# Will this change to a Trainium2 kernel pass its check?

The kernel runs 3 model parts in a row (aimv2, helium, llama1b) on the 8 cores of one Trainium2 chip. It is written with Tile and Bass and kept as a source tree under src/, which a build step joins into one file. The check builds it, runs it in the instruction-level simulator with the race detector on, and compares the outputs with a reference. The source before the change passes.

## The change

~~~diff
--- a/src/common/consts.py
+++ b/src/common/consts.py
@@ -1,5 +1,5 @@
 from src.common import arena
-from src.common.types import ALU, BF16, F32, P
+from src.common.types import ALU, BF16, F32, P, X
 NEG = -(2.0**100)
 STAT = (2.0**-8, 2.0**-10, 2.0**-11)
 PLACES = {
@@ -8,7 +8,9 @@
     "causal": ([P, P], BF16),
     "swap": ([P, P], BF16),
     "pick": ([P, 16], BF16),
-    "own_key": ([64, 16], BF16),
+    "own_key": ([P, 16], BF16),
+    "groups": ([P, 16], BF16),
+    "means": ([P, 16], BF16),
     "select": ([P, 2, 2, 4], BF16),
     "stat": ([P, 4], BF16),
     "zeros": ([P, P], BF16),
@@ -30,8 +32,14 @@
     k.give(k.dve.add(nc.vector.memset(c.blank[:], 0.0)), "blank")
     n = k.dve.add(nc.vector.memset(c.ones[:], 1.0))
     k.pool.wait(n)
-    k.pool.add(nc.gpsimd.affine_select(c.ident[:], c.ones[:], [[-1, P]], ALU.is_equal, 0.0, base=0, channel_multiplier=1))
+    made = k.pool.add(nc.gpsimd.affine_select(c.ident[:], c.ones[:], [[-1, P]], ALU.is_equal, 0.0, base=0, channel_multiplier=1))
     k.pool.add(nc.gpsimd.memset(c.exponent[:], -0.5))
+    k.dve.wait(made)
+    with nc.allow_low_precision(reason="each sum has one term that is not 0"):
+        k.dve.add(nc.vector.tensor_reduce(c.groups[:], c.ident[:].rearrange("p (g b) -> p b g", g=4)[:, 0:16, :], axis=X, op=ALU.add))
+        n = k.dve.add(nc.vector.tensor_reduce(c.means[:], c.ident[:].rearrange("p (i b) -> p b i", b=16), axis=X, op=ALU.add))
+    k.dve.wait(n)
+    k.dve.add(nc.vector.tensor_scalar(c.means[:], c.means[:], STAT[2], None, ALU.mult))
 def rest(k):
     nc, c = k.nc, k.consts
     g = nc.gpsimd
@@ -47,7 +55,8 @@
     k.pool.add(g.affine_select(c.pick[:], c.ones[:, 0:16], [[-2, 16]], ALU.is_equal, 0.0, base=-1, channel_multiplier=1))
     src = c.ones[:, 0:16].rearrange("p (s i q) -> p s i q", s=2, i=2)
     k.pool.add(g.affine_select(c.select[:], src, [[-1, 2], [-2, 2], [-32, 4]], ALU.is_equal, 0.0, base=0, channel_multiplier=1))
-    n = k.pool.add(g.affine_select(c.own_key[:], c.zeros[0:64, 0:16], [[-4, 16]], ALU.is_ge, NEG, base=0, channel_multiplier=1))
+    own, quarters = (x.rearrange("p (g q) -> p g q", g=4) for x in (c.own_key[:], c.zeros[:, 0:16]))
+    n = k.pool.add(g.affine_select(own, quarters, [[-32, 4], [-4, 4]], ALU.is_ge, NEG, base=0, channel_multiplier=1))
     k.pool.wait(n)
-    k.pool.add(g.affine_select(c.own_key[:], c.own_key[:], [[4, 16]], ALU.is_ge, NEG, base=3, channel_multiplier=-1))
+    k.pool.add(g.affine_select(own, own, [[32, 4], [4, 4]], ALU.is_ge, NEG, base=3, channel_multiplier=-1))
 
--- a/src/llama1b/config.py
+++ b/src/llama1b/config.py
@@ -5,6 +5,7 @@
 QUARTERS = 4
 COLUMNS = (HEADS + 2) * HEAD
 ROWS = SEQS * HEADS
+GROUPS, GROUP = 4, 32
 OUT = 256
 EPS = 1e-06
 SCALE = 0.125
--- a/src/llama1b/enter.py
+++ b/src/llama1b/enter.py
@@ -1,4 +1,4 @@
-from src.common import norms
+from src.common import consts, norms
 from src.common.arena import LLAMA1B
 from src.common.types import ALU, CORES, P
 from src.llama1b.config import EPS, GAIN, KT, SEQS, STAT
@@ -19,14 +19,29 @@
     k.exchange.gather(c.xR[:], c.xs[:], "R p j c -> S p R j c")
 def gain(k, c):
     columns = k.consts.gains2[:, GAIN : GAIN + KT].rearrange("p (j r) -> p r j", j=2).unsqueeze(3).to_broadcast([P, CORES, 2, SEQS])
-    out = c.xg[:].rearrange("p (r j) b -> p r j b", j=2)
+    out = c.xg[:].rearrange("p (r j) b -> p r j b", j=2)[:, :, :, 0:SEQS]
+    k.take(k.dve, "llama tables")
     c.at["gained"] = k.dve.add(k.nc.vector.tensor_tensor(out, c.xR[:], columns, ALU.mult))
     k.dve.over(c.xg)
     x = c.xR[:].rearrange("p r j c -> p (r j) c")
     c.at["squared"] = k.dve.add(k.nc.vector.tensor_tensor(c.sq[:], x, x, ALU.mult))
     k.dve.over(c.xR, c.sq)
 def sums(k, c):
-    c.at["summed"] = norms.sums(k, BANK, c.sq, STAT, c.at["squared"])
+    bank = k.bank[BANK]
+    k.take(k.pe, BANK)
+    k.pe.wait(c.at["squared"])
+    squares = c.sq[:].rearrange("p j b -> p (j b)")
+    c.at["summed"] = k.pe.add(k.nc.tensor.matmul(bank[:, 0 : KT * SEQS], k.consts.ones[:], squares, start=True, stop=True))
+    k.pe.over(c.sq, bank)
 def roots(k, c):
-    c.at["rooted"] = norms.root(k, BANK, c.mean, c.r, EPS, c.at["summed"])
+    bank = k.bank[BANK]
+    own = k.consts.means[:].unsqueeze(1).to_broadcast([P, KT, SEQS])
+    k.dve.wait(c.at["summed"])
+    squares = bank[:, 0 : KT * SEQS].rearrange("p (j b) -> p j b", j=KT)
+    n = k.dve.add(k.nc.vector.scalar_tensor_tensor(c.sq[:], squares, EPS / KT / consts.STAT[STAT], own, ALU.add, ALU.mult, accum_out=c.mean[:]))
+    k.give(n, BANK)
+    k.dve.over(bank, c.sq)
+    k.pool.wait(n)
+    c.at["rooted"] = k.pool.add(norms.inverse_root(k, c.r[:], c.mean[:]))
+    k.pool.over(c.mean, c.r)
 
--- a/src/llama1b/loads.py
+++ b/src/llama1b/loads.py
@@ -14,7 +14,7 @@
     ins = k.ins
     loads = [(c.wkv, c.wkv[:, :, i, :, :].rearrange("p r j c -> p r (j c)"), pairs(ins[f"llama1b_w_{name}"][:, :])) for i, name in enumerate("kv")]
     for raw, name in ((c.cosn, "cos"), (c.sinn, "sin")):
-        loads.append((raw, raw[:], ins[f"llama1b_{name}"][0:1, :].to_broadcast([SEQS, 32])))
+        loads.append((raw, raw[:], ins[f"llama1b_{name}"][0:1, :].to_broadcast([P, 32])))
     k.stream.load("load_llama1b", loads, after=after)
 def load_back(k, c, after):
     src = k.ins["llama1b_w_o"][:, :].rearrange("(k p) c -> p k c", p=P)
--- a/src/llama1b/mix.py
+++ b/src/llama1b/mix.py
@@ -1,23 +1,25 @@
 from src.common.arena import LLAMA1B, wide
 from src.common.types import P
-from src.llama1b.config import HEAD, HEADS, PAST, QUARTERS, ROWS, SEQS, TILES
+from src.llama1b.config import GROUPS, HEAD, HEADS, PAST, QUARTERS, SEQS, TILES
 BANK, MIX = LLAMA1B.chain, LLAMA1B.values
 def turn(k, c):
     nc, pe, dve = k.nc, k.pe, k.dve
     bank, ident = k.bank[BANK], k.consts.ident
     k.take(pe, BANK)
     pe.wait(c.at["weighed"])
-    past = wide(bank)[:, 0 : TILES * ROWS].rearrange("p (t c) -> p t c", t=TILES)
-    own = wide(bank)[0:SEQS, TILES * ROWS : (TILES + 1) * ROWS]
+    past = wide(bank)[:, 0 : TILES * P].rearrange("p (t g x) -> p t g x", t=TILES, g=GROUPS)
+    own = wide(bank)[0:SEQS, TILES * P : (TILES + 1) * P].rearrange("b (g x) -> b g x", g=GROUPS)
     for t in range(TILES):
-        nc.tensor.transpose(past[:, t, :], c.weights[:, t * P : (t + 1) * P], ident[0:ROWS, 0:ROWS])
-    n = pe.add(nc.tensor.transpose(own, c.weights[:, PAST:], ident[0:ROWS, 0:ROWS]))
+        nc.tensor.transpose(wide(bank)[:, t * P : (t + 1) * P], c.weights[:, t * P : (t + 1) * P], ident[:])
+    n = pe.add(nc.tensor.transpose(wide(bank)[0:SEQS, TILES * P : (TILES + 1) * P], c.weights[:, PAST:], ident[:]))
     pe.over(c.weights)
     dve.wait(n)
     k.take(dve, "llama tables")
     blocks = c.ownT[:].rearrange("b g (q x) -> b g q x", q=4)[:, :, :, 0:HEADS]
-    dve.add(nc.vector.tensor_copy(blocks, own.rearrange("b (g q h) -> b g q h", g=QUARTERS, q=4)))
-    c.at["weights turned"] = k.give(dve.add(nc.vector.tensor_copy(c.weightsT[:], past)), BANK)
+    used = 4 * HEADS
+    dve.add(nc.vector.tensor_copy(blocks, own[:, :, 0:used].rearrange("b g (q h) -> b g q h", q=4)))
+    dst = c.weightsT[:].rearrange("p t (g x) -> p t g x", g=GROUPS)
+    c.at["weights turned"] = k.give(dve.add(nc.vector.tensor_copy(dst, past[:, :, :, 0:used])), BANK)
     dve.over(bank, c.ownT, c.weightsT)
 def values(k, c):
     nc, pe, act = k.nc, k.pe, k.act
--- a/src/llama1b/plan.py
+++ b/src/llama1b/plan.py
@@ -1,7 +1,7 @@
 from src.common import arena
 from src.common.places import Places, per
 from src.common.types import BF16, CORES, F32, P
-from src.llama1b.config import HEAD, HEADS, KT, OUT, PAIRS, PAST, QUARTERS, ROWS, SEQS, TILES
+from src.llama1b.config import GROUP, HEAD, HEADS, KT, OUT, PAIRS, PAST, QUARTERS, ROWS, SEQS, TILES
 CACHE = {
     **per(2, "kc", [P, SEQS // 2, TILES, HEAD], BF16),
     "keysT": ([P, PAIRS, PAST], BF16),
@@ -11,32 +11,33 @@
 FRONT_B = {"wkv": ([P, CORES, 2, 2, HEAD], BF16)}
 BACK = {"wo": ([P, KT, OUT], BF16)}
 EARLY = {
-    "cosn": ([SEQS, 32], BF16),
-    "sinn": ([SEQS, 32], BF16),
+    "cosn": ([P, 32], BF16),
+    "sinn": ([P, 32], BF16),
     "xs": ([P, 2, SEQS], BF16),
     "ownT": ([SEQS, QUARTERS, P], BF16),
     "mixq": ([P, QUARTERS, HEAD], BF16),
-    "trigr": ([SEQS, 2, 2, 32], F32),
+    "trigr": ([P, 2, 2, 32], F32),
 }
-TURN_A = {"turnA": ([SEQS, HEADS + 1, HEAD], F32), "vnew": ([SEQS, HEAD], BF16)}
-TURN_B = {"turnB": ([SEQS, HEADS + 1, HEAD], F32), "knew": ([P, SEQS], BF16)}
-TURNED = {"turned": ([SEQS, HEADS + 1, HEAD], BF16)}
+TURN_A = {"turnA": ([P, HEADS + 1, HEAD], F32), "vnew": ([SEQS, HEAD], BF16)}
+TURN_B = {"turnB": ([P, HEADS + 1, HEAD], F32), "knew": ([P, SEQS], BF16)}
+TURNED = {"turned": ([P, HEADS + 1, HEAD], BF16)}
 SPREAD = {
-    "spread": ([P, PAIRS * (ROWS + 8)], BF16),
-    "trig": ([SEQS, 2, 2, 32], F32),
+    "spread": ([P, PAIRS * GROUP], BF16),
+    "trig": ([P, 2, 2, 32], F32),
+    "vparts": ([P, HEAD], BF16),
 }
 TAIL = {
     "sq": ([P, KT, SEQS], BF16),
-    "xg": ([P, KT, SEQS], BF16),
-    "weights": ([ROWS, PAST + SEQS], BF16),
+    "xg": ([P, KT, GROUP], BF16),
+    "weights": ([P, PAST + SEQS], BF16),
     "weightsT": ([P, TILES, ROWS], BF16),
     "mixs": ([P, 2, SEQS], BF16),
     "ys": ([SEQS, OUT], BF16),
-    "mean": ([SEQS, 1], F32),
-    "r": ([SEQS, 1], F32),
-    "nmax": ([ROWS, 3], F32),
-    "rsum": ([ROWS, 3], F32),
-    "rinv": ([ROWS, 1], F32),
+    "mean": ([P, 1], F32),
+    "r": ([P, 1], F32),
+    "nmax": ([P, 3], F32),
+    "rsum": ([P, 3], F32),
+    "rinv": ([P, 1], F32),
 }
 RECEIVE = {"xR": ([P, CORES, 2, SEQS], BF16), "mixR": ([P, CORES, 2, SEQS], BF16), "yN": ([SEQS, CORES, OUT], BF16)}
 class Plan(Places):
--- a/src/llama1b/qkv.py
+++ b/src/llama1b/qkv.py
@@ -1,7 +1,6 @@
-from src.common import matmul
 from src.common.arena import LLAMA1B
-from src.common.types import ACT, ALU
-from src.llama1b.config import COLUMNS, HEAD, HEADS, KT, SEQS
+from src.common.types import ACT, ALU, P
+from src.llama1b.config import COLUMNS, GROUP, GROUPS, HEAD, HEADS, KT
 BANK = LLAMA1B.qkv
 N = HEADS + 1
 def tables(k, c):
@@ -11,35 +10,39 @@
         n = pool.add(g.tensor_scalar(c.trig[:, 1, i, :], c.sinn[:], sign, None, ALU.mult))
     c.at["trig"] = n
     pool.add(g.memset(c.ownT[:], 0.0))
+    pool.add(g.memset(c.xg[:], 0.0))
     k.give(pool.add(g.memset(c.spread[:], 0.0)), "llama tables")
-    pool.over(c.cosn, c.sinn, c.trig, c.spread, c.ownT)
+    pool.over(c.cosn, c.sinn, c.trig, c.spread, c.ownT, c.xg)
 def scale_tables(k, c):
     k.act.wait(c.at["rooted"], c.at["trig"])
     c.at["trigr"] = k.act.add(k.nc.scalar.activation(c.trigr[:], c.trig[:], ACT.Copy, scale=c.r[:]))
     k.act.over(c.r, c.trig, c.trigr)
 def products(k, c, part):
-    nc, bank, q = k.nc, k.bank[BANK][0:SEQS, :], HEADS * HEAD
+    nc, bank, q = k.nc, k.bank[BANK], HEADS * HEAD
     if part == 0:
         k.take(k.pe, BANK)
         k.pe.wait(c.at["gained"])
-    for i in range(part * KT // 2, (part + 1) * KT // 2):
-        nc.tensor.matmul(bank[:, 0:q], c.xg[:, i, :], c.wq[:, i, :], start=i == 0, stop=False)
-        inst = nc.tensor.matmul(bank[:, q:COLUMNS], c.xg[:, i, :], c.wkv[:, i // 2, :, i % 2, :], start=False, stop=i == KT - 1)
+    for first in range(part * KT // 2, (part + 1) * KT // 2, GROUPS):
+        for cols, weights in ((slice(0, q), lambda i: c.wq[:, i, :]), (slice(q, COLUMNS), lambda i: c.wkv[:, i // 2, :, i % 2, :])):
+            for g in range(GROUPS):
+                i, rows = first + g, slice(g * GROUP, (g + 1) * GROUP)
+                one = dict(start=i == g and cols.start == 0, stop=i >= KT - GROUPS and cols.start == q)
+                inst = nc.tensor.matmul(bank[rows, cols], c.xg[:, i, :], weights(i), **one)
     c.at["multiplied"] = k.pe.add(inst)
-    k.pe.over(c.xg, c.wq, c.wkv, k.bank[BANK])
+    k.pe.over(c.xg, c.wq, c.wkv, bank)
 def rotate(k, c):
-    nc, dve, bank = k.nc, k.dve, k.bank[BANK][0:SEQS, :]
+    nc, dve, bank = k.nc, k.dve, k.bank[BANK]
     heads = bank[:, 0 : N * HEAD].rearrange("b (h s e) -> b h s e", h=N, s=2)
-    cos = c.trigr[:, 0, :, :].unsqueeze(1).to_broadcast([SEQS, N, 2, 32])
+    cos = c.trigr[:, 0, :, :].unsqueeze(1).to_broadcast([P, N, 2, 32])
     turnA, turnB = (x[:].rearrange("b h (s e) -> b h s e", s=2) for x in (c.turnA, c.turnB))
     dve.wait(c.at["multiplied"], c.at["trigr"])
     dve.add(nc.vector.tensor_tensor(turnA, heads, cos, ALU.mult))
     for s in range(2):
-        sin = c.trigr[:, 1, s, :].unsqueeze(1).to_broadcast([SEQS, N, 32])
+        sin = c.trigr[:, 1, s, :].unsqueeze(1).to_broadcast([P, N, 32])
         n = dve.add(nc.vector.tensor_tensor(turnB[:, :, s, :], heads[:, :, 1 - s, :], sin, ALU.mult))
     dve.wait(n)
     c.at["rotated"] = dve.add(nc.vector.tensor_tensor(c.turned[:], c.turnA[:], c.turnB[:], ALU.add))
-    n = dve.add(nc.vector.tensor_scalar(c.vnew[:], bank[:, N * HEAD : COLUMNS], c.r[:], None, ALU.mult))
-    c.at["vnew"] = k.give(n, BANK)
-    dve.over(k.bank[BANK], c.r, c.trigr, c.vnew, c.turnA, c.turnB, c.turned)
+    n = dve.add(nc.vector.tensor_scalar(c.vparts[:], bank[:, N * HEAD : COLUMNS], c.r[:], None, ALU.mult))
+    c.at["vparts"] = k.give(n, BANK)
+    dve.over(k.bank[BANK], c.r, c.trigr, c.vparts, c.turnA, c.turnB, c.turned)
 
--- a/src/llama1b/scores.py
+++ b/src/llama1b/scores.py
@@ -1,59 +1,70 @@
 from src.common import softmax
-from src.common.arena import LLAMA1B, wide
+from src.common.arena import LLAMA1B
 from src.common.types import ACT, ALU
-from src.llama1b.config import HEAD, HEADS, PAIRS, PAST, ROWS, SCALE, SEQS
+from src.llama1b.config import GROUP, GROUPS, HEAD, HEADS, PAST, SCALE, SEQS
 TURN, PASTS, NEW = LLAMA1B.chain, LLAMA1B.past, LLAMA1B.chain
+V = (HEADS + 1) * SEQS
 def spread(k, c):
     nc, pe, act, dve = k.nc, k.pe, k.act, k.dve
-    bank, ident = k.bank[TURN], k.consts.ident
+    bank, groups = k.bank[TURN], k.consts.groups
     k.take(pe, TURN)
     pe.wait(c.at["rotated"])
-    out = wide(bank)[:, 0 : (HEADS + 1) * SEQS].rearrange("p (h b) -> p h b", h=HEADS + 1)
+    out = bank[:, 0:V].rearrange("p (h b) -> p h b", h=HEADS + 1)
     for h in range(HEADS + 1):
         for s in range(2):
-            inst = nc.tensor.transpose(out[s * HEAD : (s + 1) * HEAD, h, :], c.turned[:, h, :], ident[0:SEQS, 0:SEQS])
-    n = pe.add(inst)
-    pe.over(c.turned)
-    matrix = c.spread[:].rearrange("p (j c) -> p j c", j=PAIRS)
+            nc.tensor.matmul(out[s * HEAD : (s + 1) * HEAD, h, :], c.turned[:, h, :], groups[:], start=h == 0, stop=h == HEADS)
+    pe.wait(c.at["vparts"])
+    n = pe.add(nc.tensor.matmul(bank[0:SEQS, V : V + HEAD], groups[:], c.vparts[:], start=True, stop=True))
+    pe.over(c.turned, c.vparts)
+    matrix = c.spread[:].rearrange("p (g x) -> p g x", g=GROUPS)
     done = []
     for s, lane in enumerate((act, dve)):
         lane.wait(n)
         k.take(lane, "llama tables")
         rows = slice(s * HEAD, (s + 1) * HEAD)
-        dst, src = matrix[rows, :, 4 * s : 4 * s + HEADS], out[rows, 0:HEADS, s::2].rearrange("p h j -> p j h")
+        for u in range(2):
+            at = (GROUP + 8) * u + 4 * s
+            dst, src = matrix[rows, :, at : at + HEADS], out[rows, 0:HEADS, 2 * u + s :: 4].rearrange("p h g -> p g h")
+            if lane is act:
+                lane.add(nc.scalar.activation(dst, src, ACT.Copy, scale=SCALE))
+            else:
+                lane.add(nc.vector.tensor_scalar(dst, src, SCALE, None, ALU.mult))
+        copy = nc.scalar.copy if lane is act else nc.vector.tensor_copy
+        done.append(lane.add(copy(c.knew[rows, :], out[rows, HEADS, :])))
         if lane is act:
-            lane.add(nc.scalar.activation(dst, src, ACT.Copy, scale=SCALE))
-            done.append(lane.add(nc.scalar.copy(c.knew[rows, :], out[rows, HEADS, :])))
-        else:
-            lane.add(nc.vector.tensor_scalar(dst, src, SCALE, None, ALU.mult))
-            done.append(lane.add(nc.vector.tensor_copy(c.knew[rows, :], out[rows, HEADS, :])))
-        lane.over(bank, c.spread, c.knew)
+            done.append(lane.add(copy(c.vnew[:], bank[0:SEQS, V : V + HEAD])))
+            c.at["vnew"] = done[-1]
+        lane.over(bank, c.spread, c.knew, c.vnew)
     c.at["spread"] = k.give(tuple(done), TURN)
 def scores(k, c):
     nc, pe = k.nc, k.pe
     past, new, ident = k.bank[PASTS], k.bank[NEW], k.consts.ident
+    rows = lambda g: slice(g * GROUP, (g + 1) * GROUP)
+    stationary = lambda g, u: c.spread[:, (2 * g + u) * GROUP : (2 * g + u + 1) * GROUP]
     k.take(pe, PASTS, NEW)
     pe.wait(c.at["spread"], *(c.at[x] for x in c.at if x[0] == "keys"))
-    for j in range(PAIRS):
-        one = dict(start=j == 0, stop=j == PAIRS - 1)
-        inst = nc.tensor.matmul(past[0:ROWS, :], c.spread[:, j * ROWS : (j + 1) * ROWS], c.keysT[:, j, :], **one)
+    for u in range(2):
+        for g in range(GROUPS):
+            inst = nc.tensor.matmul(past[rows(g), :], stationary(g, u), c.keysT[:, 2 * g + u, :], start=u == 0, stop=u == 1)
     c.at["scored"] = pe.add(inst)
-    for j in range(PAIRS):
-        nc.tensor.matmul(new[0:ROWS, 0:SEQS], c.spread[:, j * ROWS : (j + 1) * ROWS], c.knew[:], start=j == 0, stop=False)
-    c.at["scored new"] = pe.add(nc.tensor.matmul(new[0:ROWS, 0:SEQS], ident[0:ROWS, 0:ROWS], k.consts.own_key[:], start=False, stop=True))
+    nc.tensor.matmul(new[:, 0:SEQS], ident[:], k.consts.own_key[:], start=True, stop=False)
+    for u in range(2):
+        for g in range(GROUPS):
+            inst = nc.tensor.matmul(new[rows(g), 0:SEQS], stationary(g, u), c.knew[:], start=False, stop=u == 1)
+    c.at["scored new"] = pe.add(inst)
     pe.over(c.spread, c.knew, c.keysT, past, new)
 def exponents(k, c):
     nc, act, dve = k.nc, k.act, k.dve
     past, new = k.bank[PASTS], k.bank[NEW]
     dve.wait(c.at["scored"])
-    dve.add(softmax.negated_max(nc, c.nmax[:, 0:1], past[0:ROWS, :]))
+    dve.add(softmax.negated_max(nc, c.nmax[:, 0:1], past[:]))
     dve.wait(c.at["scored new"])
-    n = dve.add(softmax.negated_max(nc, c.nmax[:, 1:2], new[0:ROWS, 0:SEQS]))
+    n = dve.add(softmax.negated_max(nc, c.nmax[:, 1:2], new[:, 0:SEQS]))
     dve.wait(n)
     n = dve.add(nc.vector.tensor_tensor(c.nmax[:, 2:3], c.nmax[:, 0:1], c.nmax[:, 1:2], ALU.min))
     act.wait(n)
-    act.add(softmax.exponents(nc, c.weights[:, 0:PAST], past[0:ROWS, :], c.nmax[:, 2:3], c.rsum[:, 0:1]))
-    n = act.add(softmax.exponents(nc, c.weights[:, PAST:], new[0:ROWS, 0:SEQS], c.nmax[:, 2:3], c.rsum[:, 1:2]))
+    act.add(softmax.exponents(nc, c.weights[:, 0:PAST], past[:], c.nmax[:, 2:3], c.rsum[:, 0:1]))
+    n = act.add(softmax.exponents(nc, c.weights[:, PAST:], new[:, 0:SEQS], c.nmax[:, 2:3], c.rsum[:, 1:2]))
     c.at["powered"] = k.give(n, PASTS, NEW)
     act.over(past, new, c.nmax, c.weights, c.rsum)
 def divide(k, c):
~~~

## Review

The diff changes llama1b tiles from SEQS or ROWS rows to P rows, adds vparts, groups and means, and moves waits. Which addresses does src/llama1b/plan.py give to each of these groups of tiles?

~~~text
$ cat -n src/llama1b/plan.py | sed -n '1,80p'
1	from src.common import arena
2	from src.common.places import Places, per
3	from src.common.types import BF16, CORES, F32, P
4	from src.llama1b.config import HEAD, HEADS, KT, OUT, PAIRS, PAST, QUARTERS, ROWS, SEQS, TILES
5	CACHE = {
6	    **per(2, "kc", [P, SEQS // 2, TILES, HEAD], BF16),
7	    "keysT": ([P, PAIRS, PAST], BF16),
8	    "vc": ([P, SEQS, TILES, HEAD], BF16),
9	}
10	FRONT_A = {"wq": ([P, KT, HEADS * HEAD], BF16)}
11	FRONT_B = {"wkv": ([P, CORES, 2, 2, HEAD], BF16)}
12	BACK = {"wo": ([P, KT, OUT], BF16)}
13	EARLY = {
14	    "cosn": ([SEQS, 32], BF16),
15	    "sinn": ([SEQS, 32], BF16),
16	    "xs": ([P, 2, SEQS], BF16),
17	    "ownT": ([SEQS, QUARTERS, P], BF16),
18	    "mixq": ([P, QUARTERS, HEAD], BF16),
19	    "trigr": ([SEQS, 2, 2, 32], F32),
20	}
21	TURN_A = {"turnA": ([SEQS, HEADS + 1, HEAD], F32), "vnew": ([SEQS, HEAD], BF16)}
22	TURN_B = {"turnB": ([SEQS, HEADS + 1, HEAD], F32), "knew": ([P, SEQS], BF16)}
23	TURNED = {"turned": ([SEQS, HEADS + 1, HEAD], BF16)}
24	SPREAD = {
25	    "spread": ([P, PAIRS * (ROWS + 8)], BF16),
26	    "trig": ([SEQS, 2, 2, 32], F32),
27	}
28	TAIL = {
29	    "sq": ([P, KT, SEQS], BF16),
30	    "xg": ([P, KT, SEQS], BF16),
31	    "weights": ([ROWS, PAST + SEQS], BF16),
32	    "weightsT": ([P, TILES, ROWS], BF16),
33	    "mixs": ([P, 2, SEQS], BF16),
34	    "ys": ([SEQS, OUT], BF16),
35	    "mean": ([SEQS, 1], F32),
36	    "r": ([SEQS, 1], F32),
37	    "nmax": ([ROWS, 3], F32),
38	    "rsum": ([ROWS, 3], F32),
39	    "rinv": ([ROWS, 1], F32),
40	}
41	RECEIVE = {"xR": ([P, CORES, 2, SEQS], BF16), "mixR": ([P, CORES, 2, SEQS], BF16), "yN": ([SEQS, CORES, OUT], BF16)}
42	class Plan(Places):
43	    def __init__(self, arena_, work_at, receive_at):
44	        super().__init__(arena_, "l_")
45	        self.at = {}
46	        self.lay(CACHE, arena.ENTRY, arena.ENTRY_END)
47	        self.lay(FRONT_A, arena.TWIN2, arena.TWIN2_END)
48	        self.lay(SPREAD, self.lay(FRONT_B, arena.WEIGHTS1, arena.WEIGHTS1 + 4 * arena.K), arena.WEIGHTS1 + 6 * arena.K)
49	        self.lay(BACK, arena.RECEIVE, arena.RECEIVE + 8 * arena.K)
50	        self.lay(EARLY, work_at, arena.WORK2_END)
51	        rows = arena.HIDDEN1
52	        self.lay(TURN_A, rows, rows + 1408)
53	        self.lay(TURN_B, rows + 2 * 1408, rows + 3 * 1408)
54	        self.lay(TURNED, rows + 4 * 1408, rows + 4 * 1408 + 704)
55	        self.lay(TAIL, self.receive(RECEIVE, receive_at, arena.RECEIVE_END), arena.SLAB)
~~~

Plan.py lines 43 to 55 lay TURN_A, TURN_B, TURNED at strides of 2 * 1408 bytes from arena.HIDDEN1, SPREAD behind FRONT_B up to WEIGHTS1 plus 6 K, and TAIL behind the receive tiles. What are the values of these bounds in src/common/arena.py?

~~~text
$ cat -n src/common/arena.py | sed -n '1,80p'
1	from types import SimpleNamespace
2	from src.common.types import BF16, F32, P
3	SLAB = 207 * 1024
4	BANKS = 8
5	K = 1024
6	ENTRY, ENTRY_KEYS, ENTRY_END = 0, 16 * K, 24 * K
7	WEIGHTS1, WEIGHTS1_END = 24 * K, 49 * K
8	WORK1, WORK1_END = 49 * K, 88 * K
9	SOFTMAX1 = WORK1
10	HEADS1 = WORK1 + 8 * K
11	HIDDEN1, HIDDEN1_END = WORK1 + 12 * K, WORK1 + 12 * K + 7040
12	DOWN1 = WORK1_END - 11 * K
13	WEIGHTS2, WEIGHTS2_END = 88 * K, 112 * K
14	TWIN2, TWIN2_END = WEIGHTS2 + 8 * K, WEIGHTS2 + 16 * K
15	WORK2, WORK2_END = 112 * K, 132 * K
16	CONSTS, CONSTS_END = 132 * K, 136 * K
17	RECEIVE, RECEIVE_END = 136 * K, 206 * K
18	assert RECEIVE_END <= SLAB
19	AIMV2 = SimpleNamespace(
20	    rows=(0, 1, 2, 3), q=4, k=5, v=6, table=7,
21	    scores=(0, 1, 2, 3), weights=(4, 7), mix=(5, 6), project=(7, 1, 2, 3),
22	    gate=(4, 4, 6, 4), up=(5, 5, 7, 5), hidden=(0, 1), third=(4, 4, 6, 4), down=((6, 7), (2, 3), (2, 3), (2, 3)),
23	    fold=(2, 6, 2, 2), out=(2, 3, 3, 3),
24	)
25	HELIUM = SimpleNamespace(
26	    norm=(1, 0), raw=((6, 7), (6, 7), (4, 5)), swapped=(4, 5, 7), scores=((6, 7), (6, 7), (4, 5)), weights=(0, 1), project=(2, 5), halves=(7, 6),
27	)
28	LLAMA1B = SimpleNamespace(chain=3, qkv=2, past=2, values=2, keys=(6, 4, 5, 2))
29	class Arena:
30	    def __init__(self, nc, stack):
31	        self.nc = nc
32	        self.slab = stack.enter_context(nc.sbuf_tensor("slab", [P, SLAB // 2], BF16))
33	        self.base = nc.sbuf_base - SLAB
34	        self.bank = [stack.enter_context(nc.psum_tensor(f"bank{i}", [P, 512], F32)) for i in range(BANKS)]
35	        self.used = {}
36	    def place(self, name, shape, dtype, at, end=SLAB):
37	        size = 2 if dtype == BF16 else 4
38	        for n in shape[1:]:
39	            size *= n
40	        assert at % 64 == 0 and at + size <= end, (name, at, size, end)
41	        tensor = self.nc.alloc_sbuf_tensor_at(name, list(shape), dtype, offset=self.base + at)
42	        self.used[name] = (at, at + size)
43	        return tensor, -(-(at + size) // 64) * 64
44	    def lay(self, places, at, end, prefix=""):
45	        out = {}
46	        for name, (shape, dtype) in places.items():
47	            out[name], at = self.place(prefix + name, shape, dtype, at, end)
48	        return out, at
49	def wide(bank):
50	    return bank.bitcast(BF16)
~~~

Arena.py line 40 refuses a tile past its bound, so sizes decide that; it places by byte per partition and aligns to 64. Which values do src/llama1b/config.py give to HEADS, HEAD, SEQS, KT, PAST and TILES?

~~~text
$ grep -rnE . src/llama1b/config.py
1:SEQS, WIDTH, HEAD, HEADS, PAST = 16, 2048, 64, 4, 512
2:KT = 16
3:TILES = PAST // 128
4:PAIRS = SEQS // 2
5:QUARTERS = 4
6:COLUMNS = (HEADS + 2) * HEAD
7:ROWS = SEQS * HEADS
8:OUT = 256
9:EPS = 1e-06
10:SCALE = 0.125
11:GAIN = 16
12:STAT = 2
~~~

Config gives 16 SEQS, 4 HEADS, KT 16, PAST 512. The diff enlarges own_key and adds groups and means. Do PLACES in src/common/consts.py still fit?

~~~text
$ cat -n src/common/consts.py | sed -n '1,60p'
1	from src.common import arena
2	from src.common.types import ALU, BF16, F32, P
3	NEG = -(2.0**100)
4	STAT = (2.0**-8, 2.0**-10, 2.0**-11)
5	PLACES = {
6	    "ident": ([P, P], BF16),
7	    "ones": ([P, P], BF16),
8	    "causal": ([P, P], BF16),
9	    "swap": ([P, P], BF16),
10	    "pick": ([P, 16], BF16),
11	    "own_key": ([64, 16], BF16),
12	    "select": ([P, 2, 2, 4], BF16),
13	    "stat": ([P, 4], BF16),
14	    "zeros": ([P, P], BF16),
15	    "blank": ([P, 512], BF16),
16	    "exponent": ([P, 4], F32),
17	    "gains1": ([P, 16], F32),
18	    "gains2": ([P, 32], F32),
19	}
20	class Consts:
21	    def __init__(self, arena_, touched):
22	        self.tensors, self.end = arena_.lay(PLACES, arena.CONSTS, arena.CONSTS_END)
23	        self.touched = touched
24	    def __getattr__(self, name):
25	        tensor = self.__dict__["tensors"][name]
26	        self.touched[name] = tensor
27	        return tensor
28	def first(k):
29	    nc, c = k.nc, k.consts
30	    k.give(k.dve.add(nc.vector.memset(c.blank[:], 0.0)), "blank")
31	    n = k.dve.add(nc.vector.memset(c.ones[:], 1.0))
32	    k.pool.wait(n)
33	    k.pool.add(nc.gpsimd.affine_select(c.ident[:], c.ones[:], [[-1, P]], ALU.is_equal, 0.0, base=0, channel_multiplier=1))
34	    k.pool.add(nc.gpsimd.memset(c.exponent[:], -0.5))
35	def rest(k):
36	    nc, c = k.nc, k.consts
37	    g = nc.gpsimd
38	    k.pool.add(g.memset(c.zeros[:], 0.0))
39	    for i, value in enumerate(STAT):
40	        k.pool.add(g.memset(c.stat[:, i : i + 1], value))
41	    n = k.pool.add(g.tensor_scalar(c.swap[:], c.ones[:], -1.0, None, ALU.mult))
42	    k.pool.wait(n)
43	    k.pool.add(g.affine_select(c.causal[:], c.zeros[:], [[-1, P]], ALU.is_ge, NEG, base=0, channel_multiplier=1))
44	    pairs = c.swap[:].rearrange("p (i s) -> p i s", s=2)
45	    k.pool.add(g.affine_select(pairs[:, :, 0], pairs[:, :, 0], [[-2, 64]], ALU.is_equal, 0.0, base=-1, channel_multiplier=1))
46	    k.pool.add(g.affine_select(pairs[:, :, 1], c.ones[:, 0:64], [[-2, 64]], ALU.is_equal, 0.0, base=0, channel_multiplier=1))
47	    k.pool.add(g.affine_select(c.pick[:], c.ones[:, 0:16], [[-2, 16]], ALU.is_equal, 0.0, base=-1, channel_multiplier=1))
48	    src = c.ones[:, 0:16].rearrange("p (s i q) -> p s i q", s=2, i=2)
49	    k.pool.add(g.affine_select(c.select[:], src, [[-1, 2], [-2, 2], [-32, 4]], ALU.is_equal, 0.0, base=0, channel_multiplier=1))
50	    n = k.pool.add(g.affine_select(c.own_key[:], c.zeros[0:64, 0:16], [[-4, 16]], ALU.is_ge, NEG, base=0, channel_multiplier=1))
51	    k.pool.wait(n)
52	    k.pool.add(g.affine_select(c.own_key[:], c.own_key[:], [[4, 16]], ALU.is_ge, NEG, base=3, channel_multiplier=-1))
~~~

Consts.py lines 5 to 19 sum with the diff's tiles to 2944 bytes after 64-byte alignment, below 4096, with the gains behind them still to fit. The diff also moves waits. Where in src are the classes that provide give, take, wait, over and add?

~~~text
$ grep -rnE '^class |def (give|take|wait|over|add|run|load|gather|stage)\b' src
src/aimv2/project.py:5:def run(k, p, t):
src/aimv2/plan.py:58:class Plan(Places):
src/aimv2/fold.py:4:def run(k, p, t):
src/aimv2/mlp_down.py:4:def run(k, p, t, *lanes):
src/schedule.py:31:def run(tc, ins, outs):
src/common/arena.py:29:class Arena:
src/common/gains.py:9:class Gains:
src/common/core.py:5:class Core(Lanes):
src/common/core.py:15:    def take(self, lane, *names):
src/common/core.py:24:    def give(self, mark, *names):
src/common/stream.py:2:class Stream:
src/common/stream.py:7:    def load(self, name, loads, queue="sync", after=()):
src/common/lanes.py:4:class Mark:
src/common/lanes.py:14:class Lane:
src/common/lanes.py:20:    def add(self, inst):
src/common/lanes.py:24:    def wait(self, *marks):
src/common/lanes.py:31:    def over(self, *tensors):
src/common/lanes.py:33:class Lanes:
src/common/consts.py:20:class Consts:
src/common/places.py:3:class Places:
src/common/exchange.py:5:class Exchange:
src/common/exchange.py:16:    def gather(self, received, sent, pattern):
src/build.py:43:class Module:
src/build.py:158:def load(name):
src/llama1b/project.py:5:def run(k, b, c):
src/llama1b/plan.py:42:class Plan(Places):
src/helium/project.py:33:def run(k, b, t):
src/helium/plan.py:44:class Plan(Places):
~~~

Hazards named: (1) TAIL overflow; (2) lost order with llama tables, xg and vparts; (3) PSUM start flags over one bank; (4) accum_out; (5) 32-row quadrants. What do take and give do in core.py?

~~~text
$ cat -n src/common/core.py | sed -n '1,60p'
1	from src.common.arena import Arena
2	from src.common.consts import Consts
3	from src.common.lanes import Lanes
4	from src.common.stream import Stream
5	class Core(Lanes):
6	    def __init__(self, tc, ins, outs, stack):
7	        super().__init__(tc)
8	        self.nc, self.ins, self.outs = tc.nc, ins, outs
9	        self.arena = Arena(tc.nc, stack)
10	        self.bank = self.arena.bank
11	        self.consts = Consts(self.arena, self.touched)
12	        self.stream = Stream(tc)
13	        self.exchange = None
14	        self.held, self.busy = {}, set()
15	    def take(self, lane, *names):
16	        self.wait_for(lane, *names)
17	        for name in names:
18	            if isinstance(name, int):
19	                assert name not in self.busy, f"bank {name} is still in use"
20	                self.busy.add(name)
21	    def wait_for(self, lane, *names):
22	        assert not self.busy & set(names), f"of banks {names} one is still in use"
23	        lane.wait(*(self.held.get(name) for name in names))
24	    def give(self, mark, *names):
25	        for name in names:
26	            self.held[name] = mark
27	            self.busy.discard(name)
28	        return mark
~~~

Where in src/schedule.py do the llama1b stages tables, gain, sums, roots, products, rotate, spread and scores stand?

~~~text
$ cat -n src/schedule.py | sed -n '80,150p'
80	        (turn, a, 1), (down, a, 1, dve, act), (send_down, a, 1),
81	        (sq, a, 2, dve), (up, a, 2, 0), (h_weights.twice, b), (sums, a, 2), (roots, a, 2), scale(dve, 0, range(3)), (halve, a, 2), (activate, a, 2),
82	        (up, a, 2, 1), (sq, a, 3, act), scale(dve, 0, (3, 4)), (multiply, a, 2), (h_weights.angles, b, (4, 5)), (warm, 2, 3), (turn, a, 2),
83	        scale(act, 1, range(4)), (project, a, 0), scale(dve, 0, (5, 6, 7)), (warm, 2, 1),
84	        (a_fold.run, a, 1), (a_fold.send, a, 1), scale(dve, 1, (5, 6, 7)), (down, a, 2, act, act),
85	        (send_down, a, 2), scale(act, 1, (4,)), (h_weights.add_up, b, range(4)), (up, a, 3, 0), (sums, a, 3), (roots, a, 3),
86	        (h_weights.add_up, b, (5, 6, 7, 4)), (halve, a, 3), (activate, a, 3), (up, a, 3, 1), (send_x1, a, 0), (multiply, a, 3), (warm, 7, 1),
87	    ]
88	def helium(k, a, b, c):
89	    act, dve = k.act, k.dve
90	    scores, exponents, divide, weights, keys = h_att.scores, h_att.exponents, h_att.divide, h_att.weights, l_cache.steps(k, c)
91	    up, turn, down, send_down, fold, send_z = a_up.products, a_up.turn, a_down.run, a_down.send, a_fold.run, a_fold.send
92	    sq, products, sums, roots, rounded, spread = h_norm.squares, h_qkv.products, h_norm.sums, h_norm.roots, h_qkv.rounded, h_norm.spread
93	    swap, values, table, rotate, own = h_qkv.swap, h_qkv.values, h_norm.table, h_qkv.rotate, h_project.own_columns
94	    mix = lambda t, h: [(h_att.mix, b, t, h), (h_att.send, b, t, h)]
95	    return [
96	        (sq, a, b, 0, act), (h_loads.load_back, b, [a.zR[0]]), (l_loads.load_queries, c, [a.zR[0]]),
97	        (products, a, b, 0, 0), (rounded, b, 0, 0), (sums, b, 0), (roots, b, 0), (products, a, b, 0, 1), (swap, b, 0, 0),
98	        (products, a, b, 0, 2), (rounded, b, 0, 1), (rotate, b, 0, 0), (swap, b, 0, 1), (values, b, 0), (spread, b, 0), (table, b, 0), (rotate, b, 0, 1), (own, a, b, 0),
99	        (warm, 4, 3),
100	        (scores, b, 0, 0), (scores, b, 0, 1), (exponents, b, 0, 0), (exponents, b, 0, 1), (fold, a, 2), (send_z, a, 2), (warm, 5, 4),
101	        (divide, b, 0, 0), (divide, b, 0, 1), (weights, b, 0, 0, dve), (weights, b, 0, 1, act), (warm, 5, 1), *mix(0, 0), *mix(0, 1), (turn, a, 3),
102	        (down, a, 3, dve, act), (a_up.squares, a, 0, act), (up, a, 0, 0), keys[0], (a_up.sums, a, 0), (a_up.roots, a, 0), (a_up.halve, a, 0), (a_up.activate, a, 0),
103	        (up, a, 0, 1), (send_down, a, 3), (a_up.multiply, a, 0), (a_fold.all_rows, a, 1, act, 3),
104	        (h_project.run, b, 0), (l_loads.load_front, c, [b.mixb[0]]),
105	        (sq, a, b, 1, dve), (l_enter.pick, b, c), (l_enter.send, c), (products, a, b, 1, 0), (rounded, b, 1, 0), (sums, b, 1), (roots, b, 1),
106	        (products, a, b, 1, 1), (swap, b, 1, 0), (products, a, b, 1, 2), (rounded, b, 1, 1), (rotate, b, 1, 0), (swap, b, 1, 1), (values, b, 1),
107	        (spread, b, 1), (table, b, 1), (rotate, b, 1, 1), (own, a, b, 1), (fold, a, 3), (send_z, a, 3),
108	        (scores, b, 1, 0), (scores, b, 1, 1), (turn, a, 0), (l_qkv.tables, c),
109	        (l_enter.gain, c), (l_loads.load_cache, c, "k", [1], [c.xR]), (l_loads.load_cache, c, "v", [0, 1], [c.xR]), (l_loads.load_back, c, [c.xR]), (exponents, b, 1, 0), (exponents, b, 1, 1),
110	        (l_qkv.products, c, 0), (l_enter.sums, c), (l_enter.roots, c), (l_qkv.scale_tables, c), (divide, b, 1, 0), (divide, b, 1, 1),
111	        (l_qkv.products, c, 1), (l_qkv.rotate, c), (weights, b, 1, 0, act), (weights, b, 1, 1, act), keys[1], keys[2], *mix(1, 0), *mix(1, 1),
112	        (l_scores.spread, c), keys[3], (sq, a, b, 2, dve), (products, a, b, 2, 0), (rounded, b, 2, 0), (products, a, b, 2, 1), (sums, b, 2), (roots, b, 2),
113	        (swap, b, 2, 0), (products, a, b, 2, 2), (rounded, b, 2, 1), (rotate, b, 2, 0), (values, b, 2), (spread, b, 2), (swap, b, 2, 1), (table, b, 2),
114	        (rotate, b, 2, 1), (own, a, b, 2),
115	        (h_project.send, b, 0), (outputs.store_y0, a, 1), (outputs.store_y1, b, 0), (l_scores.scores, c), (scores, b, 2, 0), (scores, b, 2, 1), (l_scores.exponents, c), (exponents, b, 2, 0), (l_scores.divide, c),
116	        (down, a, 0, act, act), (a_fold.turn_rows, a, 2, 1), (send_down, a, 0), (exponents, b, 2, 1), (l_mix.turn, c), (warm, 0, 1), (divide, b, 2, 0),
117	        (l_mix.values, c), (weights, b, 2, 0, act), (divide, b, 2, 1), (a_fold.copy_rows, a, 2, dve, 1), (l_mix.lift, c), (l_mix.send, c), *mix(2, 0), (weights, b, 2, 1, dve),
118	        (warm, 2, 1), *mix(2, 1), (warm, 2, 1),
119	        (h_project.run, b, 1), (h_project.send, b, 1), (outputs.store_y0, a, 2),
120	        (l_project.run, b, c), (outputs.send_y2, c), (fold, a, 0), (h_project.run_first, b, 2), (a_fold.rows, a, 0), (a_fold.send_rows, a, 0),
121	        (h_project.run_half, b, 2, 0), (h_project.send_half, b, 0), (h_project.run_half, b, 2, 1), (h_project.send_half, b, 1),
122	        (a_fold.all_rows, a, 3, dve, 0), (outputs.close,), (outputs.store_last, a, b, c),
123	    ]
~~~

The schedule lines put tables before gain and scores after spread, all in helium. How many bytes does src/common/gains.py take behind the consts, against 4096 minus 2944?

~~~text
$ cat -n src/common/gains.py | sed -n '1,45p'
1	from src.common import arena
2	from src.common.arena import wide
3	from src.common.types import BF16, P
4	ENTRY = "aimv2_g_a"
5	FIRST = (("aimv2_g_m", 8),)
6	SECOND = (("helium_g_a", 16),)
7	THIRD = "llama1b_g_a"
8	PARTS, STEP, PAIRS = 2, 4, 8
9	class Gains:
10	    def __init__(self, arena_, at, end):
11	        self.entry, _ = arena_.place("gain_entry", [PARTS, STEP * P], BF16, arena.HIDDEN1, arena.HIDDEN1_END)
12	        self.first, at = arena_.place("gain_rows1", [8, P], BF16, at, end)
13	        self.second, at = arena_.place("gain_rows2", [16, P], BF16, at, end)
14	        self.third, self.end = arena_.place("gain_rows3", [PAIRS, 2 * P], BF16, at, end)
15	def load_entry(k):
16	    return (k.gains.entry, k.gains.entry[:], k.ins[ENTRY][:].rearrange("(a f) -> a f", a=PARTS))
17	def load_third(k):
18	    return (k.gains.third, k.gains.third[:], k.ins[THIRD][:].rearrange("(r f) -> r f", r=PAIRS))
19	def loads(k, raw, inputs):
20	    out, row = [], 0
21	    for name, n in inputs:
22	        out.append((raw, raw[row : row + n, :], k.ins[name][:].rearrange("(k p) -> k p", p=P)))
23	        row += n
24	    return out
25	def turn(k, number, which):
26	    nc, bank, columns, ident = k.nc, k.bank[number], getattr(k.consts, f"gains{which}"), k.consts.ident
27	    wide_rows, n, step, raw = ((k.gains.entry, PARTS, STEP, k.gains.first), (k.gains.third, PAIRS, 2, k.gains.second))[which - 1]
28	    rows = raw.shape[0]
29	    k.take(k.pe, number)
30	    steps = wide_rows[:].rearrange("a (p b) -> a b p", b=step)
31	    at = (0, rows)[which - 1]
32	    for b in range(step):
33	        nc.tensor.transpose(wide(bank)[:, at + n * b : at + n * (b + 1)], steps[:, b, :], ident[0:n, 0:n])
34	    at = (n * step, 0)[which - 1]
35	    mark = k.pe.add(nc.tensor.transpose(wide(bank)[:, at : at + rows], raw[:], ident[0:rows, 0:rows]))
36	    k.pe.over(raw, wide_rows)
37	    k.dve.wait(mark)
38	    k.give(k.dve.add(nc.vector.tensor_copy(columns[:], wide(bank)[:, 0 : rows + n * step])), number, f"gains{which}")
39	    k.dve.over(bank)
~~~

The constants fit: gains.py adds 256, 256 and 512 bytes, so consts end at 3968 of 4096. The PSUM hazard is open: spread starts a V product in a bank that holds finished heads, and products start four row groups. What do docs/ say of the start flag, PSUM zero regions, and accum_out of scalar_tensor_tensor?

~~~text
$ grep -rnE 'zero.?region|pending|start=|accum_out|accumulat' docs
(library or docs, not printed)
~~~

docs line 154 of 06-advanced-details.md sets the start flag's reach to the bank and the quadrants written, and leaves data. Does the page on PSUM, 02-psum.md, confirm it, and say what holds between quadrants?

~~~text
$ grep -rnE 'quadrant|has_written|zero region|partition 96|in order|concurrent' docs/trainium-docs/memories/02-psum.md
(library or docs, not printed)
~~~

The PSUM page confirmed starts per bank and quadrant, and for the simulator's group check one open group per bank and quadrant, unless skip_group_check is set; spread, scores and products keep to that. Hazard 4 is open. Where in lib is the accum_out of scalar_tensor_tensor defined?

~~~text
$ grep -rnE 'def scalar_tensor_tensor|scalar_tensor_tensor.{0,40}accum|accum_out.{0,60}(sum|add|along|free|reduc)' lib/concourse
(library or docs, not printed)
~~~

Grep pointed to bass_primitives_rust.pyi line 607 for scalar_tensor_tensor. What does its accum_out reduce?

~~~text
$ cat -n lib/concourse/bass_primitives_rust.pyi | sed -n '605,665p'
(library or docs, not printed)
~~~

The stub lists accum_out for scalar_tensor_tensor without its reduction, so it stays open. The PSUM groups closed on the lines read; the start of TAIL was not printed, and the lost waits were judged from the calls alone. Does the changed kernel pass the check?

## Verdict

1. The change splits the QKV product over four 32-row groups and widens llama1b tiles to P rows.
2. Memory: arena.py line 40 checks sizes. Constants plus gains end at 3968 of 4096 bytes, turnA and vnew fill 1280 + 128 = 1408, and SPREAD needs 512 + 512 + 128 = 1152 of 2048. TAIL takes 3972 bytes, likely within the slab.
3. xg: Pool clears it; gain now takes "llama tables" before the DVE write, and tables precedes gain at schedule.py lines 108 and 109, so no cycle shows.
4. vparts: a pe.wait call on its mark stands before the product. ACT writes vnew, sets its mark and declares it with over.
5. PSUM: by 02-psum.md line 14 one start clears over the bank of its output and the quadrants written; by line 169 the simulator's group check allows one open group per bank and quadrant, for matmuls without skip_group_check. The products, scores and spread never hold two groups open in one quadrant of a bank; the V product starts after the heads' stop. ACT reads rows 0 to 63, DVE rows 64 to 127.
6. Layout: block (g, u), row 8u + 4s + h, gives sequence 4g + 2u + s, matching own_key, keysT and ownT. The empty rows 16 to 31 of a group hold zero past scores and NEG own scores, hence finite values.
7. Open: accum_out must sum, completion order of PE column tiles, and bf16 rounding of the partial sums. The accum_out sum weighs most; it is likely a plain sum, and the others are likely harmless. The kernel likely passes.

Forecast: passes.

## The check

~~~text
tile_stack_aimv2_helium_llama1b.py: 45 modules, 1724 lines
Relative error of output 0 in the simulator: 3.684e-03
Relative error of output 1 in the simulator: 6.046e-03
Relative error of output 2 in the simulator: 7.646e-03
1 passed
~~~

## What the pass rests on

The run passed with relative errors of 3.684e-03, 6.046e-03 and 7.646e-03. In the changed source rotate writes vparts in the place of vnew; turned and vparts have separate marks. Which lines of the changed source name vparts, and is the PE wait the one between the DVE write and the PE read?

~~~text
$ grep -rnE 'vparts|at\["rotated"\]' src
src/llama1b/plan.py:27:    "vparts": ([P, HEAD], BF16),
src/llama1b/scores.py:11:    pe.wait(c.at["rotated"])
src/llama1b/scores.py:16:    pe.wait(c.at["vparts"])
src/llama1b/scores.py:17:    n = pe.add(nc.tensor.matmul(bank[0:SEQS, V : V + HEAD], groups[:], c.vparts[:], start=True, stop=True))
src/llama1b/scores.py:18:    pe.over(c.turned, c.vparts)
src/llama1b/qkv.py:44:    c.at["rotated"] = dve.add(nc.vector.tensor_tensor(c.turned[:], c.turnA[:], c.turnB[:], ALU.add))
src/llama1b/qkv.py:45:    n = dve.add(nc.vector.tensor_scalar(c.vparts[:], bank[:, N * HEAD : COLUMNS], c.r[:], None, ALU.mult))
src/llama1b/qkv.py:46:    c.at["vparts"] = k.give(n, BANK)
src/llama1b/qkv.py:47:    dve.over(k.bank[BANK], c.r, c.trigr, c.vparts, c.turnA, c.turnB, c.turned)
~~~

The grep showed that vparts is written at qkv.py line 45 and read at scores.py line 17, with the pe.wait call at line 16 between them; the call at line 11 names the earlier DVE mark of line 44. Without line 16, does the check report the write and read as unordered?

In src/llama1b/scores.py line 16 PE waits for the mark of the DVE instruction that writes vparts at qkv.py line 45. The call at line 11 names the mark of line 44, one DVE instruction before it, which does not cover the write. Without line 16 nothing read so far orders the PE matmul's read of vparts at line 17 after that write. The race detector should name the pair even if the ten head matmuls give DVE enough time to finish.

~~~diff
--- a/src/llama1b/scores.py
+++ b/src/llama1b/scores.py
@@ -13,7 +13,6 @@
     for h in range(HEADS + 1):
         for s in range(2):
             nc.tensor.matmul(out[s * HEAD : (s + 1) * HEAD, h, :], c.turned[:, h, :], groups[:], start=h == 0, stop=h == HEADS)
-    pe.wait(c.at["vparts"])
     n = pe.add(nc.tensor.matmul(bank[0:SEQS, V : V + HEAD], groups[:], c.vparts[:], start=True, stop=True))
     pe.over(c.turned, c.vparts)
     matrix = c.spread[:].rearrange("p (g x) -> p g x", g=GROUPS)
~~~

Data race: the simulator's race detector should raise RaceCondition on vparts, between the DVE tensor_scalar at qkv.py line 45 and the PE matmul at scores.py line 17; the build should pass first.

~~~text
tile_stack_aimv2_helium_llama1b.py: 45 modules, 1723 lines
Relative error of output 0 in the simulator: 3.684e-03
Relative error of output 1 in the simulator: 6.046e-03
Relative error of output 2 in the simulator: 7.646e-03
1 passed
~~~

The check passed without line 16, so the forecast was wrong and another order likely covers the read. Between rotate and spread, schedule.py line 111 puts keys and mix steps. Which DVE marks does PE wait for in the key steps of src/llama1b/cache.py?

~~~text
$ grep -rnE 'wait|take|give|lane|dve|act|number' src/llama1b/cache.py
5:def turn(k, c, first, number, lane, copy):
6:    nc, bank, half = k.nc, k.bank[number], c.kc[first // (PAIRS // 2)]
7:    k.take(k.pe, number)
16:    lane.wait(n)
18:    c.at["keys", first] = k.give(lane.add(copy(dst, out)), number)
19:    lane.over(bank, c.keysT)
21:    act, dve = (k.act, k.nc.scalar.copy), (k.dve, k.nc.vector.tensor_copy)
22:    return [(turn, c, 2 * i, BANKS[i], *(act, act, act, dve)[i]) for i in range(4)]
~~~

Which waits do the mix and weights steps of src/helium/attention.py put on PE, and on what marks, in the lines between rotate and spread?

~~~text
$ grep -rnE 'def |wait|take|give|c\.at|b\.at' src/helium/attention.py
5:def slot(t, h):
7:def scores(k, b, t, h):
10:    k.take(k.pe, number)
11:    k.pe.wait(b.at["rotated", t])
13:    b.at["scored", i] = k.pe.add(nc.tensor.matmul(bank[:, t * P : keys], k.consts.ident[:], k.consts.causal[:], start=False, stop=True))
15:def exponents(k, b, t, h):
17:    k.take(k.act, ("P", slot(t, h)))
18:    scale = (b.rq[t], b.at["scale", t], b.shift[i])
19:    b.at["powered", i] = attention.exponents(k, number, keys, b.nmax[i], b.P[slot(t, h)], b.rsum[i], b.at["scored", i], scale)
21:def divide(k, b, t, h):
23:    b.at["divided", i] = attention.divide(k, (t + 1) * P, b.P[slot(t, h)], b.rsum[i], b.rinv[i], b.at["powered", i])
24:def weights(k, b, t, h, lane):
26:    n = attention.turn(k, number, keys, b.P[s], b.at.get(("divided", i)))
27:    k.give(n, ("P", s))
28:    k.take(lane, ("PT", s))
29:    b.at["copied", i] = attention.copy(k, number, keys, b.PT[s], n, lane)
30:def mix(k, b, t, h):
33:    n = attention.mix(k, number, (t + 1) * P, b.v, b.PT[s], b.at["copied", i], b.at["scaled", t])
34:    k.give(n, ("PT", s))
35:    k.act.wait(n)
36:    k.give(k.act.add(k.nc.scalar.copy((b.mixsa, b.mixsb)[h][t][:], bank[:, 0:P])), number)
38:def send(k, b, t, h):
~~~

For the take in gain: which source lines name the marker llama tables, and who gives it and who takes it in the changed source?

~~~text
$ grep -rnE 'llama tables|c\.xg' src
src/llama1b/mix.py:17:    k.take(dve, "llama tables")
src/llama1b/enter.py:22:    out = c.xg[:].rearrange("p (r j) b -> p r j b", j=2)[:, :, :, 0:SEQS]
src/llama1b/enter.py:23:    k.take(k.dve, "llama tables")
src/llama1b/enter.py:25:    k.dve.over(c.xg)
src/llama1b/scores.py:23:        k.take(lane, "llama tables")
src/llama1b/qkv.py:13:    pool.add(g.memset(c.xg[:], 0.0))
src/llama1b/qkv.py:14:    k.give(pool.add(g.memset(c.spread[:], 0.0)), "llama tables")
src/llama1b/qkv.py:15:    pool.over(c.cosn, c.sinn, c.trig, c.spread, c.ownT, c.xg)
src/llama1b/qkv.py:30:                inst = nc.tensor.matmul(bank[rows, cols], c.xg[:, i, :], weights(i), **one)
src/llama1b/qkv.py:32:    k.pe.over(c.xg, c.wq, c.wkv, bank)
~~~

Cache.py lines 7 and 18 show a bank take and give but no vparts mark. Attention.py line 38 holds a send, which play.py line 18 runs after the flush of line 17: it stands between rotate and spread, so lanes.py line 27 drops the mark. Tables and gain have none between them. Does the take at enter.py line 23 guard xg?

Line 23 of src/llama1b/enter.py makes DVE wait for Pool's memset of spread, which follows the memset of xg (qkv.py lines 13 and 14). Gain then writes columns 0 to 15 of each block of xg. Schedule.py lines 108 and 109 put tables directly before gain in one section, so this mark, unlike the vparts mark, is not dropped. Without it DVE can write xg before Pool clears it: two unordered writes, and possibly zeros over the gained activations. The vparts wait was inert, as a section boundary already ordered that pair.

~~~diff
--- a/src/llama1b/enter.py
+++ b/src/llama1b/enter.py
@@ -20,7 +20,6 @@
 def gain(k, c):
     columns = k.consts.gains2[:, GAIN : GAIN + KT].rearrange("p (j r) -> p r j", j=2).unsqueeze(3).to_broadcast([P, CORES, 2, SEQS])
     out = c.xg[:].rearrange("p (r j) b -> p r j b", j=2)[:, :, :, 0:SEQS]
-    k.take(k.dve, "llama tables")
     c.at["gained"] = k.dve.add(k.nc.vector.tensor_tensor(out, c.xR[:], columns, ALU.mult))
     k.dve.over(c.xg)
     x = c.xR[:].rearrange("p r j c -> p (r j) c")
~~~

Data race: the simulator's race detector should raise RaceCondition on xg, between Pool's memset at qkv.py line 13 and the DVE tensor_tensor of gain in enter.py; the build should pass first.

~~~text
tile_stack_aimv2_helium_llama1b.py: 45 modules, 1723 lines
E   concourse.bass_interp.WorkerRaceCondition: Worker process crashed during simulation: 1 (exit code 1), 2 (exit code 1), 6 (exit code 1), 7 (exit code 1), 8 (exit code 1)
E   Worker 1 raised bass_rust.RaceCondition: Single-core race (core 0)
E   WRITE(timed_kernel/l_xg_331) without proper synchronization with prior op WRITE(timed_kernel/l_xg_331) which is Pool instruction #42, but this WRITE is only synchronized with Pool instructions through #35.
E   Prior Instruction I-1832 :  PL Memset out=[dt.bfloat16@timed_kernel/l_xg_331_set:[[512, 128], [1, 512]]] mode=Const constant=0  update:S[pool]++1 layer=timed_kernel
E   Current Instruction I-1834 : DVE TensorTensor wait:S[collective_16_88]>=16 out=[dt.bfloat16@timed_kernel/l_xg_331_set:[[512, 128], [32, 16], [1, 16]]] in=[dt.bfloat16@timed_kernel/l_xR_327_set:[[256, 128], [1, 256]], dt.float32@timed_kernel/gains2_108_set+16:[[32, 128], [1, 8], [8, 2], [0, 16]]] op=AluOpType.mult  update:S[dve]++1 layer=timed_kernel
E   Prior WRITE AP: PhysicalAccessPattern(ap=[[512, 128], [1, 512]], offset=0, dtype=dt.bfloat16, dynamic_ap_info=None, memref='timed_kernel/l_xg_331', memsetref='timed_kernel/l_xg_331_set', shape_register=None, bass_ap=None)
E   Current WRITE AP: PhysicalAccessPattern(ap=[[512, 128], [32, 16], [1, 16]], offset=0, dtype=dt.bfloat16, dynamic_ap_info=None, memref='timed_kernel/l_xg_331', memsetref='timed_kernel/l_xg_331_set', shape_register=None, bass_ap=None)
E   Shadow view of prior WRITE:871
E   Shadow view of current WRITE:886
E   Prior Instruction Traceback:
E     File "test_sim_stack_aimv2_helium_llama1b.py", line 1161, in test_tile_stack_aimv2_helium_llama1b
E       _rtest()
E     File "test_sim_stack_aimv2_helium_llama1b.py", line 867, in test_tile_stack_aimv2_helium_llama1b
E       _ret = tile_stack_aimv2_helium_llama1b_kernel(tc, ins, outs)
E     File "src/main.py:14, in tile_stack_aimv2_helium_llama1b_kernel
E       schedule__run(tc, ins, outs)
E     File "src/schedule.py:41, in schedule__run
E       common_play__play(k, "helium", schedule__helium(k, a, b, c))
E     File "src/common/play.py:17, in common_play__play
E       flush()
E     File "src/common/play.py:10, in flush
E       fn(k, *args)
E     File "src/llama1b/qkv.py:13, in llama1b_qkv__tables
E       pool.add(g.memset(c.xg[:], 0.0))
E   Current Instruction Traceback:
E     File "test_sim_stack_aimv2_helium_llama1b.py", line 1161, in test_tile_stack_aimv2_helium_llama1b
E       _rtest()
E     File "test_sim_stack_aimv2_helium_llama1b.py", line 867, in test_tile_stack_aimv2_helium_llama1b
E       _ret = tile_stack_aimv2_helium_llama1b_kernel(tc, ins, outs)
E     File "src/main.py:14, in tile_stack_aimv2_helium_llama1b_kernel
E       schedule__run(tc, ins, outs)
E     File "src/schedule.py:41, in schedule__run
E       common_play__play(k, "helium", schedule__helium(k, a, b, c))
E     File "src/common/play.py:17, in common_play__play
E       flush()
E     File "src/common/play.py:10, in flush
E       fn(k, *args)
E     File "src/llama1b/enter.py:23, in llama1b_enter__gain
E       c.at["gained"] = k.dve.add(k.nc.vector.tensor_tensor(out, c.xR[:], columns, common_types__ALU.mult))
E   caused by RuntimeError: in instruction I-1834: OpDebugInfo(OpDebugInfoData { op_name: None, tensorizer_id: None, filename: Some("tile_stack_aimv2_helium_llama1b.py"), lineno: Some(1283), bass_funcname: Some("llama1b_enter__gain"), kernel_name: Some("test_tile_stack_aimv2_helium_llama1b:timed_kernel"), 
E   (The other workers' errors are in this exception's `raised`, and on stderr.)
1 failed
~~~

## Why

At src/llama1b/qkv.py line 13 Pool clears the whole tile xg, and gain in src/llama1b/enter.py then writes columns 0 to 15 of each block on DVE. Both steps lie in one section, where the take of "llama tables" orders the writes. Without it the run raised RaceCondition on xg: DVE was synchronized with Pool only through #35, the memset being #42. No run isolates the PSUM groups or the row layout.

The first try slipped in holding that PE waits at scores.py line 16: a send between rotate and spread ends the section, so lanes.py line 27 drops the mark. That run passed without the call.

In the changed kernel, a wait call on a mark from an earlier section could go, while two writes to xg by different engines within one section held with the take and raced without it.

Read before the verdict: src/llama1b/plan.py:1-80, src/common/arena.py:1-80, src/common/consts.py:1-60, src/common/core.py:1-60, src/schedule.py:80-150, src/common/gains.py:1-45, lib/concourse/bass_primitives_rust.pyi:605-665.
